# Will this change to a Trainium2 kernel pass its check?

The kernel runs 3 model parts in a row (loftr, citri, dsdec) on the 8 cores of one Trainium2 chip. It is written with Tile and Bass and kept as a source tree under src/, which a build step joins into one file. The check builds it, runs it in the instruction-level simulator with the race detector on, and compares the outputs with a reference. The source before the change passes.

## The change

~~~diff
--- a/src/dsdec/load.py
+++ b/src/dsdec/load.py
@@ -14,8 +14,9 @@
 def early(k):
     return by_heads(k, "w_uk") + whole(k, "w_kv", "dsdec_w_kv") + halves(k, "w_qd", "dsdec_w_q")
 def middle(k):
-    return (by_heads(k, "w_uv") + halves(k, "w_gate", "dsdec_w_gate") + whole(k, "w_od", "dsdec_w_o")
-            + halves(k, "w_upd", "dsdec_w_up"))
+    return by_heads(k, "w_uv") + whole(k, "w_od", "dsdec_w_o")
+def late(k):
+    return halves(k, "w_gate", "dsdec_w_gate") + halves(k, "w_upd", "dsdec_w_up")
 def last(k):
     down, at, out = k.ins["dsdec_w_down"][:, :].rearrange("(r x) n -> x r n", r=8), 0, []
     for m, size in enumerate(PIECES):
--- a/src/schedule.py
+++ b/src/schedule.py
@@ -89,11 +89,11 @@
     gather(k, 3, k["land_m"][:, :, :], k["mixTd"][:, :, :].rearrange("p h t -> p (h t)"))
     y1 = [(k.outs[1][128 * r:128 * r + 256, :], k.rows1[r:r + 2].rearrange("r p f -> (r p) f")) for r in range(0, 8, 2)]
     k.stream.pause("land_m")
-    store(k, *y1[0])
+    k.stream.run("stream_last", dsdec_load.last(k))
     dsdec.out(k)
     gather(k, 4, k["land_x"][:, :, :], k["x2s16"][:, :])
     k.stream.pause("land_x")
-    for pair in y1[1:]:
+    for pair in y1:
         store(k, *pair)
     dsdec.ffn_up(k)
     gather(k, 5, k["land_h"][:, :, :], k["hidTd"][:, :, :].rearrange("p m t -> p (m t)"))
~~~

## Review

The change splits middle in src/dsdec/load.py into middle and late, and in src/schedule.py adds a run of last and moves a store. Which lists does load.py build, and what do halves, whole and last emit?

~~~text
$ cat -n src/dsdec/load.py | sed -n '1,60p'
1	from src.dsdec.config import PIECES, ROT, SEQS
2	def halves(k, slot, name):
3	    source = k.ins[name][:, :].rearrange("(h c p) n -> h p c n", h=2, p=128)
4	    return [(f"{slot}{i}", k[f"{slot}{i}"][:, :, :], source[i]) for i in range(2)]
5	def cache(k):
6	    lat = k.ins["dsdec_lat_past"][:, :, :].rearrange("b (p s) c -> b p s c", p=128)
7	    rot = k.ins["dsdec_rot_past"][:, :, :].rearrange("(i t) (p s) c -> t i p s c", t=2, p=128)
8	    pairs = [("rot", k["rot"][:, i, :, ROT * t:ROT * t + ROT], rot[t, i]) for i in range(SEQS // 2) for t in range(2)]
9	    return [(f"lat{b}", k[f"lat{b}"][:, :, :], lat[b]) for b in range(SEQS)] + pairs
10	def by_heads(k, slot):
11	    return [(slot, k[slot][:, :, :, :], k.ins["dsdec_" + slot][:, :, :].rearrange("(c p) h e -> p c h e", p=128))]
12	def whole(k, slot, name):
13	    return [(slot, k[slot][:, :, :], k.ins[name][:, :].rearrange("(c p) n -> p c n", p=128))]
14	def early(k):
15	    return by_heads(k, "w_uk") + whole(k, "w_kv", "dsdec_w_kv") + halves(k, "w_qd", "dsdec_w_q")
16	def middle(k):
17	    return (by_heads(k, "w_uv") + halves(k, "w_gate", "dsdec_w_gate") + whole(k, "w_od", "dsdec_w_o")
18	            + halves(k, "w_upd", "dsdec_w_up"))
19	def last(k):
20	    down, at, out = k.ins["dsdec_w_down"][:, :].rearrange("(r x) n -> x r n", r=8), 0, []
21	    for m, size in enumerate(PIECES):
22	        out.append(("w_downd", k["w_downd"][0:size, :, m, :], down[at:at + size]))
23	        at += size
24	    return out
25	def constants(k):
26	    out = [("turns", k["turns"][:, i, :], k.ins[name][0:1, :].to_broadcast([128, 32]))
27	           for i, name in enumerate(("dsdec_cos", "dsdec_sin"))]
28	    row = k.ins["dsdec_g_c"][:].rearrange("(r c) -> r c", r=1)
29	    return out + [("g_c", k["g_c"][:, :], row.to_broadcast([SEQS, 512]))]
~~~

load.py lines 16 to 24 give middle and last. The change adds a stream run and moves a store in src/schedule.py near line 89. What does src/schedule.py hold from line 80 to the end?

~~~text
$ cat -n src/schedule.py | sed -n '80,130p'
80	    k.stream.pause("land_q")
81	    k.stream.run("stream_late", dsdec_load.last(k))
82	    store(k, k.outs[0][0:1024, :], k.rows0.rearrange("r p f -> (r p) f"))
83	    store(k, k.outs[0][1024:1280, :], k.tail0.rearrange("r p f -> (r p) f"))
84	    dsdec.score(k)
85	    rows_to_first(k, 7, [(lambda r: k.rows1[r, 0::2, :], k["y1"][0:64, :]), (lambda r: k.rows1[r, 1::2, :], k["y1"][64:128, :])], [k.rows1])
86	    dsdec.attend(k)
87	    scatter(k, 2, k["land_c"][:, :, :], k["msg_c"][:, :, :])
88	    dsdec.values(k)
89	    gather(k, 3, k["land_m"][:, :, :], k["mixTd"][:, :, :].rearrange("p h t -> p (h t)"))
90	    y1 = [(k.outs[1][128 * r:128 * r + 256, :], k.rows1[r:r + 2].rearrange("r p f -> (r p) f")) for r in range(0, 8, 2)]
91	    k.stream.pause("land_m")
92	    store(k, *y1[0])
93	    dsdec.out(k)
94	    gather(k, 4, k["land_x"][:, :, :], k["x2s16"][:, :])
95	    k.stream.pause("land_x")
96	    for pair in y1[1:]:
97	        store(k, *pair)
98	    dsdec.ffn_up(k)
99	    gather(k, 5, k["land_h"][:, :, :], k["hidTd"][:, :, :].rearrange("p m t -> p (m t)"))
100	    dsdec.ffn_down(k)
101	    gather(k, 6, k["land_y"][:, :, :], k["ys"][:, :], last=True)
102	    out = k.outs[2][:, :].rearrange("t (r h c) -> h t r c", r=8, h=2)
103	    for half, engine in enumerate((k.nc.sync, k.nc.scalar)):
104	        engine.dma_start(out=out[half], in_=k["land_y"][64 * half:64 * half + 48, :, :])
~~~

Lines 80 to 104 show last running at line 81 as stream_late, a line that the change leaves in place, so last would run twice while late has no call in the shown edits. Does any line in src name late, middle or last of the loader?

~~~text
$ grep -rnE 'dsdec_load|\blate\b|\.middle\(|\.last\(|stream_late|stream_last' src
src/schedule.py:9:from src.dsdec import load as dsdec_load
src/schedule.py:30:    k.stream.run("stream_loftr", loftr_load.weights(k, "w_k", "w_v", "w_q", "w_o") + dsdec_load.cache(k)[0:3])
src/schedule.py:32:    k.stream.group("tables", nc.sync, consts.rest(k, table) + dsdec_load.constants(k))
src/schedule.py:55:    lat = dsdec_load.cache(k)
src/schedule.py:61:    loftr.middle(k)
src/schedule.py:66:    k.stream.run("stream_query", dsdec_load.early(k) + lat[4:] + citri_load.scale(k))
src/schedule.py:72:    k.stream.run("stream_gate", dsdec_load.middle(k))
src/schedule.py:81:    k.stream.run("stream_late", dsdec_load.last(k))
~~~

The grep over src shows no use of late of the loader; line 81 calls last and the new line calls it again. Where do w_gate, w_upd and w_downd occur?

~~~text
$ grep -rnE 'w_gate|w_upd|w_downd|w_od|stream_' src
src/main.py:13:        "dsdec_w_gate": (None, ALL),
src/schedule.py:30:    k.stream.run("stream_loftr", loftr_load.weights(k, "w_k", "w_v", "w_q", "w_o") + dsdec_load.cache(k)[0:3])
src/schedule.py:56:    k.stream.run("stream_loftr2", [lat[3], up, down])
src/schedule.py:57:    k.stream.run("stream_citri", citri_load.weights(k))
src/schedule.py:66:    k.stream.run("stream_query", dsdec_load.early(k) + lat[4:] + citri_load.scale(k))
src/schedule.py:72:    k.stream.run("stream_gate", dsdec_load.middle(k))
src/schedule.py:81:    k.stream.run("stream_late", dsdec_load.last(k))
src/common/stream.py:5:        self.ring = [k.tc.alloc_semaphore(f"stream_{i}") for i in range(RING)]
src/dsdec/merge.py:31:                                 k["w_od"][:, i, PART * half:PART * half + PART], start=i == 0, stop=i == CHUNKS - 1,
src/dsdec/plan.py:9:                                                      ("w_gate", HID, "diag", 0, "up", "ffn_up"),
src/dsdec/plan.py:10:                                                      ("w_upd", HID, "wa", 14592, "conv", "ffn_up")) for i in range(2)]
src/dsdec/plan.py:18:        Slot("w_od", (128, CHUNKS, SLICE), BF16, "cup", 11264, "down", "merge"),
src/dsdec/plan.py:20:        Slot("w_downd", (128, 8, 3, SLICE), BF16, "cdown", 0, "kept", "ffn_down"),
src/dsdec/run.py:66:    with Section(k, "dsdec_out", pe="ones land_m w_od b2 b7", dve="xs x2s x2s16 b2") as s:
src/dsdec/run.py:70:    with Section(k, "dsdec_up", pe="ones ident land_x h2Td w_gate0 w_gate1 w_upd0 w_upd1 fold small hidd b2 b3 b4 b5 b6 b7",
src/dsdec/run.py:76:    with Section(k, "dsdec_down", pe="ones land_h w_downd b1 b7", dve="ys x2s b1") as s:
src/dsdec/ffn.py:37:        for n, w in enumerate(("w_gate", "w_upd")):
src/dsdec/ffn.py:62:                                     k["w_downd"][0:size, r, n, PART * half:PART * half + PART], start=r + n == 0,
src/dsdec/load.py:17:    return (by_heads(k, "w_uv") + halves(k, "w_gate", "dsdec_w_gate") + whole(k, "w_od", "dsdec_w_o")
src/dsdec/load.py:18:            + halves(k, "w_upd", "dsdec_w_up"))
src/dsdec/load.py:22:        out.append(("w_downd", k["w_downd"][0:size, :, m, :], down[at:at + size]))
~~~

The grep shows w_gate and w_upd as slots at plan.py lines 9 and 10, read in the dsdec_up Section at run.py line 70 and filled from load.py only in middle; w_downd is read at run.py line 76. How does Stream emit loads, waits and pauses?

~~~text
$ cat -n src/common/stream.py | sed -n '1,60p'
1	RING = 4
2	class Stream:
3	    def __init__(self, k):
4	        self.k, self.next = k, 0
5	        self.ring = [k.tc.alloc_semaphore(f"stream_{i}") for i in range(RING)]
6	    def run(self, name, loads):
7	        k, engine = self.k, self.k.nc.sync
8	        done, count = {}, {}
9	        with k.tc.tile_critical(name=name, done=done):
10	            for slot, out, source in loads:
11	                sem = self.ring[self.next % RING]
12	                self.next += 1
13	                if sem.name in count:
14	                    engine.wait_ge(sem, count[sem.name])
15	                engine.dma_start(out=out, in_=source).then_inc(sem, 16)
16	                count[sem.name] = count.get(sem.name, 0) + 16
17	                done.setdefault((sem, count[sem.name]), []).append(k[slot][:])
18	    def pause(self, landing):
19	        sync = self.k.nc.sync
20	        sync.keepalive_nop([sync.lower_ap(self.k[landing][:])])
21	    def group(self, name, engine, loads):
22	        k, done = self.k, {}
23	        sem = k.tc.alloc_semaphore(name)
24	        with k.tc.tile_critical(name=name, done=done):
25	            for _, out, source in loads:
26	                engine.dma_start(out=out, in_=source).then_inc(sem, 16)
27	            done[sem, 16 * len(loads)] = [k[slot][:] for slot in dict.fromkeys(load[0] for load in loads)]
~~~

stream.py line 14 waits only on counts inside one block. The load and run.py lines already shown make dsdec_up the reader of w_gate and w_upd. Which instructions in ffn.py read those tensors and w_downd, and on which operands?

~~~text
$ cat -n src/dsdec/ffn.py | sed -n '1,75p'
1	from src.common import norms
2	from src.common.names import ACT, ALU
3	from src.common.sync import wait
4	from src.common.vectors import of
5	from src.dsdec.config import CHUNKS, EPS, HID, PAD, PART, PIECES, WIDTH
6	TURN, GATED, FOLD, HIDDEN, OUT = (3, 4), 5, 6, 2, 1
7	def factor(k, s):
8	    nc, small = k.nc, k["small"]
9	    m = s.act(nc.scalar.activation(k["junk"][:, :], k["land_x"][:, :, :].rearrange("p r c -> p (r c)"), ACT.Square,
10	                                   accum_out=small[:, 0:1]))
11	    return m
12	def fold(k, s, ready):
13	    nc, small, out = k.nc, k["small"], k.bank(FOLD)[:, 0:1]
14	    wait(nc.tensor, ready)
15	    wait(nc.vector, s.pe(nc.tensor.matmul(out, k["fold"][:, :], small[:, 0:1], start=True, stop=True)))
16	    m = s.dve(nc.vector.tensor_scalar(small[:, 2:3], out, 1.0 / WIDTH, EPS, ALU.mult, ALU.add))
17	    return norms.root(k, s, small[:, 3:4], small[:, 2:3], k["half"][:, :], m)
18	def up(k, s):
19	    nc, v, turned = k.nc, k.nc.vector, []
20	    squares = factor(k, s)
21	    for half, bank in enumerate(TURN):
22	        ps = k.bank16(bank)[:, 0:512].rearrange("p (c t) -> p c t", t=PAD)
23	        for q in range(4):
24	            m = nc.tensor.transpose(ps[:, 2 * q:2 * q + 2, :].rearrange("p c t -> p (c t)"), k["land_x"][:, 4 * half + q, :],
25	                                    k["ident"][:, :])
26	        wait(v, s.pe(m))
27	        for lo in (0, 4):
28	            c = 8 * half + lo
29	            gain = of(k, "dsdec_g_m", c, 4).unsqueeze(2).to_broadcast([128, 4, PAD])
30	            turned.append(s.dve(v.tensor_tensor(k["h2Td"][:, c:c + 4, :], ps[:, lo:lo + 4, :], gain, ALU.mult)))
31	    out = k.bank(GATED)
32	    for c in range(CHUNKS):
33	        if c % 4 == 0:
34	            wait(nc.tensor, turned[c // 4])
35	        if c == 4:
36	            root = fold(k, s, squares)
37	        for n, w in enumerate(("w_gate", "w_upd")):
38	            m = nc.tensor.matmul(out[PAD * n:PAD * n + PAD, 0:HID], k["h2Td"][:, c, :], k[f"{w}{c // 8}"][:, c % 8, :],
39	                                 start=c == 0, stop=c == CHUNKS - 1, skip_group_check=True)
40	    m = s.pe(m)
41	    wait(nc.scalar, m, root)
42	    low, high = slice(0, PAD), slice(PAD, 2 * PAD)
43	    g = s.act(nc.scalar.activation(k["gated"][high, :], out[low, 0:HID], ACT.Silu, scale=k["small"][low, 3:4]))
44	    wait(v, g)
45	    m = s.dve(v.scalar_tensor_tensor(k["hidd"][:, :], out[high, 0:HID], k["small"][high, 3:4], k["gated"][high, :],
46	                                     ALU.mult, ALU.mult))
47	    ps, at = k.bank16(HIDDEN)[:, 0:3 * PAD].rearrange("p (m t) -> p m t", m=3), 0
48	    wait(nc.tensor, m)
49	    for n, size in enumerate(PIECES):
50	        m = nc.tensor.transpose(ps[0:size, n, :], k["hidd"][:, at:at + size], k["ident"][0:PAD, 0:PAD])
51	        at += size
52	    wait(v, s.pe(m))
53	    s.dve(v.tensor_copy(k["hidTd"][:, 0:2, :], ps[:, 0:2, :]))
54	    s.dve(v.tensor_copy(k["hidTd"][0:PIECES[2], 2, :], ps[0:PIECES[2], 2, :]))
55	def down(k, s):
56	    nc = k.nc
57	    out = k.bank(OUT)[:, 0:PART]
58	    for r in range(8):
59	        for n, size in enumerate(PIECES):
60	            for half in range(2):
61	                m = nc.tensor.matmul(out[PAD * half:PAD * half + PAD, :], k["land_h"][0:size, r, PAD * n:PAD * n + PAD],
62	                                     k["w_downd"][0:size, r, n, PART * half:PART * half + PART], start=r + n == 0,
63	                                     stop=r == 7 and n == 2, skip_group_check=True)
64	    wait(nc.vector, s.pe(m))
65	    s.dve(nc.vector.tensor_tensor(k["ys"][:, :], out, k["x2s"][:, :], ALU.add))
~~~

ffn.py line 38 has the tensor engine read w_gate and w_upd, which no load now fills. What in the libraries describes a check of uninitialised reads and its reach?

~~~text
$ grep -rnE 'uninitialized|uninitialised' lib/concourse
(library or docs, not printed)
~~~

plan.py lines 9 and 10 put w_gate in diag and w_upd in wa at 14592. Which other slots lie in diag or wa, and so may have written those bytes before dsdec_up?

~~~text
$ grep -rnE '"(diag|wa)"' src
src/citri/plan.py:12:        Slot("diag_a", (128, 2, TAPS, 256), BF16, "wa", 0, "taps", "conv"),
src/citri/plan.py:13:        Slot("diag_b", (128, 2, TAPS, 256), BF16, "diag", 0, "taps", "conv"),
src/common/arena.py:7:    "wa": 32 * KB,
src/common/arena.py:13:    "diag": 11 * KB,
src/loftr/plan.py:43:        Slot("w_q", (128, 4, 512), BF16, "wa", 0, "load", "query"),
src/loftr/plan.py:44:        Slot("w_k", (128, 4, 512), BF16, "wa", 4096, "load", "keys"),
src/loftr/plan.py:45:        Slot("w_v", (128, 4, 512), BF16, "wa", 8192, "load", "keys"),
src/loftr/plan.py:46:        Slot("w_o", (128, 4, 512), BF16, "wa", 12288, "load", "attn_out"),
src/loftr/plan.py:47:        Slot("w_mup", (128, 4, 1024), BF16, "wa", 16384, "load", "mlp"),
src/loftr/plan.py:48:        Slot("w_mdown", (128, 8, 512), BF16, "wa", 24576, "load", "mlp"),
src/dsdec/plan.py:8:             for n, cols, region, at, first, last in (("w_qd", OWN_HEADS * QUERY, "wa", 0, "up", "project"),
src/dsdec/plan.py:9:                                                      ("w_gate", HID, "diag", 0, "up", "ffn_up"),
src/dsdec/plan.py:10:                                                      ("w_upd", HID, "wa", 14592, "conv", "ffn_up")) for i in range(2)]
src/dsdec/plan.py:15:        Slot("w_kv", (128, CHUNKS, KV), BF16, "wa", 12288, "conv", "project"),
src/dsdec/plan.py:16:        Slot("w_uk", (128, LATC, OWN_HEADS, 128), BF16, "wa", 30720, "conv", "uk"),
src/dsdec/plan.py:17:        Slot("ukT", (128, OWN_HEADS, 512), BF16, "wa", 30720, "uk_out", "absorb"),
src/dsdec/plan.py:19:        Slot("w_uv", (128, LATC, OWN_HEADS, 128), BF16, "wa", 25856, "conv", "mix_d"),
~~~

The grep lists diag_b in diag and diag_a, w_mup and w_mdown in wa. The grep of the libraries pointed to bass_interp_rust.pyi line 453 for the check of uninitialised reads. Does the simulator treat bytes last written as another tensor as a bad read?

~~~text
$ cat -n lib/concourse/bass_interp_rust.pyi | sed -n '444,480p'
(library or docs, not printed)
~~~

bass_interp_rust.pyi lines 461 to 465 say that, with the check of uninitialised reads on, as it is by default, a read raises for unwritten bytes or another tensor's. Which lines write or use diag_b, the earlier holder of diag?

~~~text
$ grep -rnE 'diag_b|diag_a|"diag"|diag_' src
src/citri/plan.py:12:        Slot("diag_a", (128, 2, TAPS, 256), BF16, "wa", 0, "taps", "conv"),
src/citri/plan.py:13:        Slot("diag_b", (128, 2, TAPS, 256), BF16, "diag", 0, "taps", "conv"),
src/citri/taps.py:5:    return k["diag_a" if c < 2 else "diag_b"][:, c % 2]
src/citri/taps.py:7:    with Section(k, f"citri_taps{c}", pool="ident taps " + ("diag_a" if c < 2 else "diag_b")) as s:
src/common/arena.py:13:    "diag": 11 * KB,
src/loftr/run.py:33:                 dve="sx inv mixa mixb mixT stats statsb stat_a stat_b x2na x2nb vecs h2T x2a x2b ident taps diag_a xT_lo edges "
src/loftr/run.py:57:        s.early(first, "diag_a")
src/loftr/run.py:60:        s.early(last, "diag_b")
src/dsdec/plan.py:9:                                                      ("w_gate", HID, "diag", 0, "up", "ffn_up"),
~~~

The second load of w_downd adds PIECES writes to one ring block. What are PIECES, which decide whether the block waits inside itself, and the other sizes in config.py?

~~~text
$ cat -n src/dsdec/config.py | sed -n '1,40p'
1	SEQS, TOKENS, HEADS, OWN_HEADS = 6, 48, 16, 2
2	PAD = 64
3	WIDTH, CHUNKS = 2048, 16
4	NOPE, ROT = 128, 64
5	QUERY = NOPE + ROT
6	LAT, LATC = 512, 4
7	PAST, PASTC = 512, 4
8	KV = (512 + ROT) // 8
9	PARTS = LATC + 1
10	ROWS = SEQS * HEADS
11	SLICE, PART = WIDTH // 8, 128
12	HID = 352
13	PIECES = (128, 128, 96)
14	SCALE = 0.072168784
15	EPS = 1e-6
~~~

config.py gives three PIECES. The grep puts users of diag_b in src/citri/taps.py lines 5 to 7 and src/loftr/run.py line 60. Which instruction writes diag_b?

~~~text
$ cat -n src/citri/taps.py | sed -n '1,30p'
1	from src.citri.config import HALF, TAPS
2	from src.common.names import ALU
3	from src.common.sync import Section
4	def diag(k, c):
5	    return k["diag_a" if c < 2 else "diag_b"][:, c % 2]
6	def by_pool(k, c):
7	    with Section(k, f"citri_taps{c}", pool="ident taps " + ("diag_a" if c < 2 else "diag_b")) as s:
8	        shape = [128, TAPS, 128]
9	        for h in range(2):
10	            taps = k["taps"][:, :].rearrange("p (j h c) -> p j h c", j=TAPS, h=2)[:, :, h, c:c + 1]
11	            s.pool(k.nc.gpsimd.tensor_tensor(diag(k, c)[:, :, 128 * h:128 * h + 128],
12	                                             k["ident"][:, :].unsqueeze(1).to_broadcast(shape), taps.to_broadcast(shape), ALU.mult))
13	def by_dve(k, s, c):
14	    for j in range(TAPS):
15	        for h in range(2):
16	            tap = 8 * j + HALF * h + c
17	            m = k.nc.vector.tensor_scalar(diag(k, c)[:, j, 128 * h:128 * h + 128], k["ident"][:, :], k["taps"][:, tap:tap + 1],
18	                                          None, ALU.mult)
19	    return s.dve(m)
~~~

taps.py lines 10 to 12 write diag_b, which shares diag from offset 0 with the w_gate halves. No loader call for late exists in src or the shown edits. Does the check on the changed kernel stop at the w_gate read?

## Verdict

1. The change takes w_gate and w_upd out of middle into late. The shown edits add no call of late, and the grep of src found none. Schedule line 81 still runs last, and the new stream_last runs it again.
2. Before, stream_gate (line 72) loaded both weights, and done made dsdec_up wait for them.
3. Now ffn.py lines 37 to 39 still read w_gate0 with no load. Tile has no write of that tensor to wait for. The region diag holds three slots: diag_b from offset 0, written by taps.py lines 10 to 12, and the two w_gate halves, a pair that starts at offset 0. The bytes therefore belong to diag_b. The simulator raises on such a read by default (bass_interp_rust.pyi lines 461 to 465); whether the check keeps that default was not seen. This risk weighs most and likely fires.
4. Semaphores: middle drops from six loads to two, last has three pieces on a ring of four, so stream.py line 14 adds no wait inside these blocks.
5. Memory: the second w_downd load rewrites the same values before dsdec_down, which waits through done. No bad value follows.
6. Queue order: stream_last follows the land_m pause on sync. The store y1[0] is only later. Tile's ordering of links was not read, so this stays open with low weight.

Forecast: bad read.

## The check

~~~text
tile_stack_loftr_citri_dsdec.py: 48 modules, 1696 lines
E   concourse.bass_interp.WorkerFailure: Worker process crashed during simulation: 1 (exit code 1), 4 (exit code 1), 5 (exit code 1)
E   Worker 1 raised RuntimeError: Attempt to read data for sbuf tensor timed_kernel/w_gate0_200 (id: 113) accessed memory that's potentially conflicting with
E     - timed_kernel/diag_b_164 (debug: Some(OpDebugInfo(OpDebugInfoData { op_name: None, tensorizer_id: None, filename: Some("tile_stack_loftr_citri_dsdec.py"), lineno: Some(71), bass_funcname: Some("common_arena__Memory.__init__"), kernel_name: Some("test_tile_stack_loftr_citri_dsdec:timed_kernel"), 
E    [len(self.mem_ids) = 170]
E   caused by RuntimeError: in instruction I-6436: OpDebugInfo(OpDebugInfoData { op_name: None, tensorizer_id: None, filename: Some("tile_stack_loftr_citri_dsdec.py"), lineno: Some(899), bass_funcname: Some("dsdec_ffn__up"), kernel_name: Some("test_tile_stack_loftr_citri_dsdec:timed_kernel"), 
E   (The other workers' errors are in this exception's `raised`, and on stderr.)
1 failed
~~~

## Finding the cause

The check raised at the read of w_gate0 whose bytes belong to diag_b, in dsdec_ffn__up, as the missing load makes likely. Which lines of the changed src now call middle, late and last of the loader?

~~~text
$ grep -rnE 'dsdec_load\.(early|middle|late|last)|stream_l|def (late|last|middle)' src
src/schedule.py:30:    k.stream.run("stream_loftr", loftr_load.weights(k, "w_k", "w_v", "w_q", "w_o") + dsdec_load.cache(k)[0:3])
src/schedule.py:56:    k.stream.run("stream_loftr2", [lat[3], up, down])
src/schedule.py:66:    k.stream.run("stream_query", dsdec_load.early(k) + lat[4:] + citri_load.scale(k))
src/schedule.py:72:    k.stream.run("stream_gate", dsdec_load.middle(k))
src/schedule.py:73:def last_layer(k):
src/schedule.py:81:    k.stream.run("stream_late", dsdec_load.last(k))
src/schedule.py:92:    k.stream.run("stream_last", dsdec_load.last(k))
src/loftr/run.py:28:def middle(k):
src/dsdec/load.py:16:def middle(k):
src/dsdec/load.py:18:def late(k):
src/dsdec/load.py:20:def last(k):
~~~

The grep shows late defined at load.py line 18 with no call, and last called at schedule.py lines 81 and 92. The patch makes line 81 run late. Does the check then pass, or does another message appear?

The message names a read of w_gate0 whose bytes conflict with diag_b, in an instruction of dsdec_ffn__up. That read is the matmul of src/dsdec/ffn.py line 38. The change moved the loads of w_gate and w_upd out of middle into late at load.py line 18, but the grep of src shows no call of late; schedule.py line 81, named stream_late, still runs last, and line 92 runs last again. No load therefore writes w_gate0 before dsdec_up. plan.py puts w_gate in diag, where taps.py lines 10 to 12 wrote diag_b over 2*11*256*2 = 11264 bytes, so the bytes still belong to diag_b. Running late at line 81 loads w_gate and w_upd there and leaves w_downd to line 92.

~~~diff
--- a/src/schedule.py
+++ b/src/schedule.py
@@ -78,7 +78,7 @@
     scatter(k, 1, k["land_k"][:, :, :], k["kvs"][:, :], "R (S j) f -> S j R f")
     dsdec.wait_for_queries(k)
     k.stream.pause("land_q")
-    k.stream.run("stream_late", dsdec_load.last(k))
+    k.stream.run("stream_late", dsdec_load.late(k))
     store(k, k.outs[0][0:1024, :], k.rows0.rearrange("r p f -> (r p) f"))
     store(k, k.outs[0][1024:1280, :], k.tail0.rearrange("r p f -> (r p) f"))
     dsdec.score(k)
~~~

The check likely passes: w_gate and w_upd are written through their own tensors before dsdec_up, whose reads wait on the done values of stream_late, and w_downd is loaded once, in stream_last, before dsdec_down. The message on w_gate0 should be gone.

~~~text
tile_stack_loftr_citri_dsdec.py: 48 modules, 1696 lines
Relative error of output 0 in the simulator: 2.714e-03
Relative error of output 1 in the simulator: 3.326e-03
Relative error of output 2 in the simulator: 4.614e-03
1 passed
~~~

## Why

The change moved the loads of w_gate and w_upd from middle into late in src/dsdec/load.py, but src/schedule.py never called late: line 81 still ran last, and line 92 ran it again. The matmul at src/dsdec/ffn.py line 38 then read w_gate0 in the diag region, where src/citri/taps.py had written diag_b, and worker 1 raised a RuntimeError naming w_gate0 and diag_b. Replacing last by late at line 81 was the one edit before the check passed, so the pair of runs bears out the missing call; the same edit also removed the repeated load of w_downd, which the runs do not isolate. In these runs, the kernel passed where a run in src/schedule.py loaded w_gate before dsdec.ffn_up, and failed where no run did.

Read before the verdict: src/dsdec/load.py:1-60, src/schedule.py:80-130, src/common/stream.py:1-60, src/dsdec/ffn.py:1-75, lib/concourse/bass_interp_rust.pyi:444-480, src/dsdec/config.py:1-40, src/citri/taps.py:1-30.
